# Will this change to a Trainium2 kernel pass its check?

The kernel runs 3 model parts in a row (bertl, mixerl, mpt1b) on the 8 cores of one Trainium2 chip. It is written with Tile and Bass and kept as a source tree under src/, which a build step joins into one file. The check builds it, runs it in the instruction-level simulator with the race detector on, and compares the outputs with a reference. The source before the change passes.

## The change

~~~diff
--- a/src/bertl/outproj.py
+++ b/src/bertl/outproj.py
@@ -36,7 +36,7 @@
     rows, pair = GROUPS[g][1], ROWS[g][3]
     x1T = a["x1T" + g]
     out = (lambda f: x1T[:, :, f, :]) if g == "A" else (lambda f: x1T[:, f, :])
-    for m in flip_rows(k, a["nrm" + g][:], rows, pair, out, a["cols0"], COL["g_a"], COL["b_a"], *normed):
+    for m in flip_rows(k, a["nrm" + g][:], rows, pair, [(slice(0, rows), out)], a["cols0"], COL["g_a"], COL["b_a"], *normed)[0]:
         s.ends(m, x1T, a.pairs[pair], a["cols0"])
     s.ends(s.pe.last(), a["nrm" + g], a["ident"])
 def first(k):
--- a/src/common/flip.py
+++ b/src/common/flip.py
@@ -1,28 +1,29 @@
 from src.common.ctx import ACT, ALU
-def flip_rows(k, src, rows, pair, out, cols, gain, bias, *after):
+def flip_rows(k, src, rows, pair, parts, cols, gain, bias, *after):
     nc, a, s = k.nc, k.a, k.s
-    marks = []
+    banks, full = [a.pairs[pair][:, half, : 4 * rows] for half in range(2)], []
     for half in range(2):
-        bank = a.pairs[pair][:, half, : 4 * rows]
         s.pe.wait(k.free[2 * pair + half], *after)
         for n in range(4):
             f = 4 * half + n
-            mm = nc.tensor.matmul(bank[:, n * rows : (n + 1) * rows], lhsT=src[:, f * 128 : (f + 1) * 128], rhs=a["ident"][:rows, :rows], start=True, stop=True)
-        full = s.pe.mark(mm)
-        line = s.dve if half else s.act
-        line.wait(full)
-        for n in range(4):
-            f = 4 * half + n
-            g = cols[:, gain + f : gain + f + 1] if gain is not None else None
-            b = cols[:, bias + f : bias + f + 1] if bias is not None else None
-            dst, psum = out(f), bank[:, n * rows : (n + 1) * rows]
-            if len(dst.shape) > 2:
-                psum = psum.rearrange("p (c t) -> p c t", c=dst.shape[1])
-            if half:
-                inst = nc.vector.tensor_scalar(out=dst, in0=psum, scalar1=g, scalar2=b, op0=ALU.mult, op1=ALU.add)
-            else:
-                inst = nc.scalar.activation(out=dst, in_=psum, func=ACT.Identity, bias=b, scale=g)
-        k.free[2 * pair + half] = line.mark(inst)
-        marks.append(k.free[2 * pair + half])
+            mm = nc.tensor.matmul(banks[half][:, n * rows : (n + 1) * rows], lhsT=src[:, f * 128 : (f + 1) * 128], rhs=a["ident"][:rows, :rows], start=True, stop=True)
+        full.append(s.pe.mark(mm))
+    marks = []
+    for part, out in parts:
+        marks.append([])
+        for half, line in enumerate((s.act, s.dve)):
+            line.wait(full[half])
+            for n in range(4):
+                f = 4 * half + n
+                g, b = (cols[:, c + f : c + f + 1] for c in (gain, bias))
+                dst, psum = out(f), banks[half][:, n * rows + part.start : n * rows + part.stop]
+                if len(dst.shape) > 2:
+                    psum = psum.rearrange("p (c t) -> p c t", c=dst.shape[1])
+                if half:
+                    inst = nc.vector.tensor_scalar(out=dst, in0=psum, scalar1=g, scalar2=b, op0=ALU.mult, op1=ALU.add)
+                else:
+                    inst = nc.scalar.activation(out=dst, in_=psum, func=ACT.Identity, bias=b, scale=g)
+            k.free[2 * pair + half] = line.mark(inst)
+            marks[-1].append(k.free[2 * pair + half])
     return marks
 
--- a/src/mixerl/channelnorm.py
+++ b/src/mixerl/channelnorm.py
@@ -19,10 +19,12 @@
         s.ends(m, a["x1m"], a["ot"], a["y0A"], ln, a["n1"])
 def flip(k):
     a = k.a
+    parts = [(slice(0, 64), lambda f: a["n1T0"][:, f, :]), (slice(64, 96), lambda f: a["n1T1"][:, f, :])]
     with Section(k, "flip_c") as s:
-        marks = flip_rows(k, a["n1"][:], 96, 3, lambda f: a["n1T"][:, :, f, :], a["cols1"], COL["g_c0"], COL["b_c0"])
-        for m in marks:
-            s.ends(m, a["n1T"], a.pairs[3], a["cols1"])
+        marks = flip_rows(k, a["n1"][:], 96, 3, parts, a["cols1"], COL["g_c0"], COL["b_c0"])
+        for i in range(2):
+            for m in marks[i]:
+                s.ends(m, a[f"n1T{i}"], *([a.pairs[3], a["cols1"]] if i else []))
         s.ends(s.pe.last(), a["n1"], a["ident"])
 def keep(k):
     a = k.a
--- a/src/mixerl/plan.py
+++ b/src/mixerl/plan.py
@@ -14,11 +14,12 @@
     "h1": (189952, (128, 4, 128), BF, 3, 3),
     "o2": (190976, (128, 6, 128), BF, 3, 3),
     "n1": (196096, (96, 1024), BF, 3, 3),
-    "n1T": (206848, (128, 2, 8, 48), BF, 3, 4),
-    "alln0": (88576, (128, 8, 8, 48), BF, 3, 4),
-    "alln1": (94720, (128, 8, 8, 48), BF, 3, 4),
-    "mhid0": (109056, (128, 4, 3, 128), BF, 4, 4),
-    "mhid1": (112128, (128, 4, 3, 128), BF, 4, 4),
+    "n1T0": (206848, (128, 8, 64), BF, 3, 4),
+    "n1T1": (207872, (128, 8, 32), BF, 3, 4),
+    "alln0": (88576, (128, 8, 8, 64), BF, 3, 4),
+    "alln1": (96768, (128, 8, 8, 32), BF, 3, 4),
+    "mhid0": (109056, (128, 4, 4, 128), BF, 4, 4),
+    "mhid1": (113152, (128, 4, 2, 128), BF, 4, 4),
     "y1": (204800, (96, 1024), BF, 4, 5),
 }
 for _j, _at in enumerate((67584, 69632, 71680, 77824, 133632, 135680)):
--- a/src/schedule.py
+++ b/src/schedule.py
@@ -109,27 +109,32 @@
     with Link(k, "channels", 13, [a[n][:] for n in outs]) as link:
         channelnorm.flip(k)
         for c in range(2):
-            link.gather(a[f"alln{c}"][:], a["n1T"][:, c], "R p k t -> S p R k t", hold=True)
+            link.gather(a[f"alln{c}"][:], a[f"n1T{c}"][:], "R p k t -> S p R k t", hold=True)
         channelnorm.keep(k)
-        warm(k, 26, 0)
+        warm(k, 30, 0)
         for j in range(6, 10):
             send_part(k, link, f"rp{j}", f"part{j}")
-        mpt1b_loads.down(k)
         folds = iter(range(16))
+        def unit(name, n_folds):
+            if isinstance(name, tuple):
+                up(k, "cwu", f"alln{name[0]}", f"mhid{name[0]}", name[1], "mixerl")
+            else:
+                down(k, "cwd", f"mhid{name // 4}", name % 4, f"mpart{name}")
+                send_part(k, link, f"mrp{name}", f"mpart{name}")
+                copy_out(k, 0, name)
+            for _ in range(n_folds):
+                fold.fold(k, next(folds))
         for m in range(4):
-            up(k, "cwu", "alln0", "mhid0", m, "mixerl")
-            fold.fold(k, next(folds))
-        for j in range(6):
-            down(k, "cwd", f"mhid{j // 3}", j % 3, f"mpart{j}")
-            send_part(k, link, f"mrp{j}", f"mpart{j}")
-            for _ in range(3 if j < 4 else 0):
-                fold.fold(k, next(folds))
-            copy_out(k, 0, j)
-            for m in {0: (0, 1), 1: (2,), 2: (3,)}.get(j, ()):
-                up(k, "cwu", "alln1", "mhid1", m, "mixerl")
-            if j == 2:
-                secondnorm.add_up(k, "B", [6, 7, 8, 9])
+            unit((0, m), 1)
+        unit((1, 0), 1)
+        for j in range(4):
+            unit(j, 2)
+        for m in range(1, 4):
+            unit((1, m), 1)
+        secondnorm.add_up(k, "B", [6, 7, 8, 9])
         finish.begin(k, 0, [0, 1, 2])
+        unit(4, 0)
+        unit(5, 0)
         finish.finish(k, 0, [3], lambda made: norm.norm(k, made))
         norm.flip(k)
         link.gather(a["palln"][:], a["pnT"][:], "R p k t -> S p R k t", hold=True)
~~~

## Review

The diff removes mpt1b_loads.down(k) from the hunk at src/schedule.py line 109 and reorders units there. What does the schedule issue before, within and after the "channels" link, and where else does mpt1b_loads appear in these lines?

~~~text
$ cat -n src/schedule.py | sed -n '84,163p'
84	                residual.keep(k, "B")
85	                up(k, "wu", "allxB", "hidB", 0, "bertl")
86	        secondnorm.add_up(k, "A", [0, 1, 2, 3, 4], residual=True)
87	        up(k, "wu", "allxB", "hidB", 1, "bertl")
88	        secondnorm.add_up(k, "A", [5])
89	        secondnorm.second_norm(k, "A")
90	        tokennorm.norm(k)
91	        link.scatter(a["ht"][:], a["h"][:], "R (j q) (S c) -> S (R q) j c", S=8, q=16)
92	        for m in range(2, 4):
93	            up(k, "wu", "allxB", "hidB", m, "bertl")
94	        warm(k, 4, 0)
95	        for j in (6, 7):
96	            down(k, "wd", "hidB", j - 6, f"part{j}")
97	        warm(k, 14, 0)
98	        tokenmix.up(k)
99	        tokenmix.down(k)
100	        link.scatter(a["ot"][:], a["o2"][:], "R (S q) j c -> S (j q) (R c)", hold=True, S=8, q=16)
101	        rows_out(k, link, 0, 0, 6, a["y0A"][:])
102	        for j in (8, 9):
103	            down(k, "wd", "hidB", j - 6, f"part{j}")
104	        warm(k, 12, 0)
105	        channelnorm.norm(k)
106	def third_link(k):
107	    a = k.a
108	    outs = ("alln0", "alln1", *(f"mrp{j}" for j in range(6)), *(f"rp{j}" for j in range(6, 10)), "palln")
109	    with Link(k, "channels", 13, [a[n][:] for n in outs]) as link:
110	        channelnorm.flip(k)
111	        for c in range(2):
112	            link.gather(a[f"alln{c}"][:], a["n1T"][:, c], "R p k t -> S p R k t", hold=True)
113	        channelnorm.keep(k)
114	        warm(k, 26, 0)
115	        for j in range(6, 10):
116	            send_part(k, link, f"rp{j}", f"part{j}")
117	        mpt1b_loads.down(k)
118	        folds = iter(range(16))
119	        for m in range(4):
120	            up(k, "cwu", "alln0", "mhid0", m, "mixerl")
121	            fold.fold(k, next(folds))
122	        for j in range(6):
123	            down(k, "cwd", f"mhid{j // 3}", j % 3, f"mpart{j}")
124	            send_part(k, link, f"mrp{j}", f"mpart{j}")
125	            for _ in range(3 if j < 4 else 0):
126	                fold.fold(k, next(folds))
127	            copy_out(k, 0, j)
128	            for m in {0: (0, 1), 1: (2,), 2: (3,)}.get(j, ()):
129	                up(k, "cwu", "alln1", "mhid1", m, "mixerl")
130	            if j == 2:
131	                secondnorm.add_up(k, "B", [6, 7, 8, 9])
132	        finish.begin(k, 0, [0, 1, 2])
133	        finish.finish(k, 0, [3], lambda made: norm.norm(k, made))
134	        norm.flip(k)
135	        link.gather(a["palln"][:], a["pnT"][:], "R p k t -> S p R k t", hold=True)
136	def fourth_link(k):
137	    a = k.a
138	    every = [k.every[0][768:1280, :], k.every[1][:, :], k.every[2][:, :]]
139	    secondnorm.second_norm(k, "B")
140	    with Link(k, "mpt", 18, [a[f"prp{i}"][:] for i in range(8)] + every) as link:
141	        warm(k, 16, 0)
142	        for m in range(8):
143	            k.stream.drip()
144	            mlp.up(k, a[f"pwu{m // 4}"], a["palln"], a["phid"], m, None, 0, wm=m % 4)
145	            if m == 1:
146	                finish.finish(k, 1, [4, 5])
147	                rows_out(k, link, 0, 6, 10, a["y0B"][:])
148	                rows_out(k, link, 1, 0, 6, a["y1"][:])
149	        copies = iter([*((0, j) for j in range(6, 10)), *((1, j) for j in range(6))])
150	        for i, (g, n) in enumerate(mpt1b.PIECES):
151	            for _ in range(2 if i < 5 else 0):
152	                copy_out(k, *next(copies))
153	            mlp.down(k, a[f"pwd{n}"], a["phid"], g, a[f"ppart{i}"])
154	            link.scatter(a[f"prp{i}"][:], a[f"ppart{i}"][:], "R (S x) n -> S (R x) n", S=8)
155	            if i >= mpt1b.LAG:
156	                finish_piece(k, link, i - mpt1b.LAG)
157	        for i in range(len(mpt1b.PIECES) - mpt1b.LAG, len(mpt1b.PIECES)):
158	            finish_piece(k, link, i)
159	def finish_piece(k, link, i):
160	    g, n = mpt1b.PIECES[i]
161	    mpt1b_finish.finish(k, i)
162	    send_piece(k, link, g, n, k.a[f"y2_{i}"])
163	    if n >= 2:
~~~

These lines show mpt1b_loads.down(k) at line 117 ahead of all folds, and fourth_link reading a pwd tile at line 153. With the call gone, who requests the pwd loads, and where are mhid, alln and n1T named across the tree?

~~~text
$ grep -rnE 'pwd|mpt1b_loads|mhid|alln|n1T|"y1"|drip|flip_rows' src
src/mpt1b/norm.py:6:    x, ln = a["y1"], a["ln6"]
src/mpt1b/plan.py:3:    "palln": (127488, (128, 8, 8, 32), BF, 4, 5),
src/mpt1b/plan.py:11:    PLAN[f"pwd{_i}"] = (_at, (128, 8, 512), BF, 4, 5)
src/mpt1b/finish.py:9:        nc.tensor.matmul(bank, lhsT=odd, rhs=a["y1"][:64, n % 2 * 512 : n % 2 * 512 + 512], start=True, stop=False)
src/mpt1b/finish.py:14:        s.ends(full, a["ident"], a["y1"], a["s16"], a[f"prp{i}"])
src/mpt1b/loads.py:6:        k.stream.later(k.a[f"pwd{i}"], k.ins["mpt1b_w_down"], 512 * i)
src/bertl/outproj.py:4:from src.common.flip import flip_rows
src/bertl/outproj.py:39:    for m in flip_rows(k, a["nrm" + g][:], rows, pair, out, a["cols0"], COL["g_a"], COL["b_a"], *normed):
src/schedule.py:20:from src.mpt1b import loads as mpt1b_loads
src/schedule.py:42:    k.stream.drip()
src/schedule.py:46:    k.stream.drip()
src/schedule.py:70:        mpt1b_loads.up(k)
src/schedule.py:108:    outs = ("alln0", "alln1", *(f"mrp{j}" for j in range(6)), *(f"rp{j}" for j in range(6, 10)), "palln")
src/schedule.py:112:            link.gather(a[f"alln{c}"][:], a["n1T"][:, c], "R p k t -> S p R k t", hold=True)
src/schedule.py:117:        mpt1b_loads.down(k)
src/schedule.py:120:            up(k, "cwu", "alln0", "mhid0", m, "mixerl")
src/schedule.py:123:            down(k, "cwd", f"mhid{j // 3}", j % 3, f"mpart{j}")
src/schedule.py:129:                up(k, "cwu", "alln1", "mhid1", m, "mixerl")
src/schedule.py:135:        link.gather(a["palln"][:], a["pnT"][:], "R p k t -> S p R k t", hold=True)
src/schedule.py:143:            k.stream.drip()
src/schedule.py:144:            mlp.up(k, a[f"pwu{m // 4}"], a["palln"], a["phid"], m, None, 0, wm=m % 4)
src/schedule.py:148:                rows_out(k, link, 1, 0, 6, a["y1"][:])
src/schedule.py:153:            mlp.down(k, a[f"pwd{n}"], a["phid"], g, a[f"ppart{i}"])
src/common/flip.py:2:def flip_rows(k, src, rows, pair, out, cols, gain, bias, *after):
src/common/stream.py:42:    def drip(self, n=1):
src/mixerl/channelnorm.py:3:from src.common.flip import flip_rows
src/mixerl/channelnorm.py:23:        marks = flip_rows(k, a["n1"][:], 96, 3, lambda f: a["n1T"][:, :, f, :], a["cols1"], COL["g_c0"], COL["b_c0"])
src/mixerl/channelnorm.py:25:            s.ends(m, a["n1T"], a.pairs[3], a["cols1"])
src/mixerl/plan.py:17:    "n1T": (206848, (128, 2, 8, 48), BF, 3, 4),
src/mixerl/plan.py:18:    "alln0": (88576, (128, 8, 8, 48), BF, 3, 4),
src/mixerl/plan.py:19:    "alln1": (94720, (128, 8, 8, 48), BF, 3, 4),
src/mixerl/plan.py:20:    "mhid0": (109056, (128, 4, 3, 128), BF, 4, 4),
src/mixerl/plan.py:21:    "mhid1": (112128, (128, 4, 3, 128), BF, 4, 4),
src/mixerl/plan.py:22:    "y1": (204800, (96, 1024), BF, 4, 5),
src/mixerl/finish.py:26:            m = s.dve.mark(nc.vector.tensor_tensor(out=a["y1"][rows, c], in0=a.pairs[pair][rows, n, :], in1=a["x1m"][rows, c], op=ALU.add))
src/mixerl/finish.py:29:        s.ends(then(marks) if then else m, a["y1"])
~~~

The grep over src/ shows one request line for pwd, src/mpt1b/loads.py:6, and the down call stands at src/schedule.py:117 alone. Does that line sit in down or in the up function called at src/schedule.py:70, and does down have another caller inside the file?

~~~text
$ grep -rnE . src/mpt1b/loads.py
1:def up(k):
2:    for i in range(2):
3:        k.stream.later(k.a[f"pwu{i}"], k.ins["mpt1b_w_up"], 512 * i)
4:def down(k):
5:    for i in range(4):
6:        k.stream.later(k.a[f"pwd{i}"], k.ins["mpt1b_w_down"], 512 * i)
~~~

The same grep places the drip method at src/common/stream.py:42, and k.stream.later is what src/mpt1b/loads.py:6 calls. How does the stream queue a load, when does drip issue it, and does anything else drain the queue?

~~~text
$ cat -n src/common/stream.py | sed -n '1,75p'
1	HEAD, BODY, DRIP = 12, 4, 2
2	class Stream:
3	    def __init__(self, k):
4	        self.k, self.n, self.ring, self.waiting = k, 0, None, []
5	        self.rings = {n: [k.tc.alloc_semaphore(f"load{n}_{i}") for i in range(n)] for n in (HEAD, BODY, DRIP)}
6	        self.turns = dict.fromkeys(self.rings, 0)
7	        self.gate_sem, self.gates = k.tc.alloc_semaphore("gate"), 0
8	        self.use(HEAD)
9	    def use(self, ring):
10	        self.ring = ring
11	    def _next(self, ring, n=1):
12	        at = self.turns[ring]
13	        self.turns[ring] += n
14	        return [(at + i) % ring for i in range(n)]
15	    def load(self, tensor, parts, queue=None):
16	        k = self.k
17	        sem = self.rings[self.ring][self._next(self.ring)[0]]
18	        self.n += 1
19	        with k.tc.tile_critical(name=f"load{self.n}", done={(sem, 16 * len(parts)): [tensor[:]]}):
20	            for out, src in parts:
21	                (queue or k.nc.sync).dma_start(out=out, in_=src).then_inc(sem, 16)
22	    def _pieces(self, tensor, src, c0):
23	        kt, m = tensor.shape[1], tensor.shape[2]
24	        rows = src[:, c0 : c0 + m].rearrange("(k p) m -> p k m", p=128)
25	        step = max(1, 1024 // m)
26	        return [(tensor[:, i : i + step, :], rows[:, i : i + step, :]) for i in range(0, kt, step)]
27	    def weight(self, tensor, src, c0=0):
28	        k, ring, pieces = self.k, self.rings[self.ring], self._pieces(tensor, src, c0)
29	        counts, done = [0] * len(ring), {}
30	        self.n += 1
31	        with k.tc.tile_critical(name=f"load{self.n}", done=done):
32	            for r, (out, rows) in zip(self._next(self.ring, len(pieces)), pieces):
33	                if counts[r]:
34	                    k.nc.sync.wait_ge(ring[r], counts[r])
35	                k.nc.sync.dma_start(out=out, in_=rows).then_inc(ring[r], 16)
36	                counts[r] += 16
37	            done.update({(ring[r], c): [tensor[:]] for r, c in enumerate(counts) if c})
38	    def row(self, tensor, src):
39	        self.load(tensor, [(tensor[:], src[:].unsqueeze(0).broadcast_to(list(tensor.shape)))])
40	    def later(self, tensor, src, c0=0):
41	        self.waiting += [(tensor, *piece) for piece in self._pieces(tensor, src, c0)]
42	    def drip(self, n=1):
43	        k = self.k
44	        for tensor, out, src in self.waiting[:n]:
45	            sem = self.rings[DRIP][self._next(DRIP)[0]]
46	            self.n += 1
47	            self.gates += 1
48	            with k.tc.tile_critical(name=f"load{self.n}", done={(sem, 16): [tensor[:]]}):
49	                k.nc.tensor.nop().then_inc(self.gate_sem, 1)
50	                k.nc.sync.wait_ge(self.gate_sem, self.gates)
51	                k.nc.sync.dma_start(out=out, in_=src).then_inc(sem, 16)
52	        del self.waiting[:n]
~~~

src/mpt1b/loads.py:6 is in down, line 70 calls only up, and drip issues nothing but what later queued. So pwd0 to pwd3 appear to lose their load. What do the helpers at src/schedule.py:42 and 46 do, and what do up and down assume about the waiting queue?

~~~text
$ cat -n src/schedule.py | sed -n '22,83p'
22	def run(tc, ins, outs):
23	    k = Ctx(tc, ins, outs)
24	    k.a = Arena(tc.nc, plan_of([plan.PLAN, bertl_plan.PLAN, mixerl_plan.PLAN, mpt1b_plan.PLAN]))
25	    k.sems, k.stream = Sems(tc), stream.Stream(k)
26	    k.every = [tc.nc.dram_tensor(f"every{i}", list(o.shape), BF) for i, o in enumerate(outs)]
27	    with tc.manual_schedule():
28	        tc.nc.scalar.preload_act_table_set("natural_log_exp_and_others")
29	        bertl_loads.head(k)
30	        consts.matrices(k)
31	        k.pid = tc.nc.sync.partition_id()
32	        bertl_loads.own_rows(k)
33	        k.stream.use(stream.BODY)
34	        bertl_loads.rest(k)
35	        bertl_loads.vectors(k, "vecs1", mixerl.VECS)
36	        mixerl_loads.weights(k)
37	        first_link(k)
38	        second_link(k)
39	        third_link(k)
40	        fourth_link(k)
41	def up(k, w, x, hid, m, layer):
42	    k.stream.drip()
43	    cols, col = ("cols0", bertl.COL["b_up"]) if layer == "bertl" else ("cols1", mixerl.COL["b_c0up"])
44	    mlp.up(k, k.a[w], k.a[x], k.a[hid], m, k.a[cols], col)
45	def down(k, w, hid, j, part):
46	    k.stream.drip()
47	    mlp.down(k, k.a[w], k.a[hid], j, k.a[part])
48	def send_part(k, link, dst, src):
49	    link.scatter(k.a[dst][:], k.a[src][:], "R (S q) n -> S (R q) n", S=8)
50	def first_link(k):
51	    a = k.a
52	    with Link(k, "attention", 4, [a[n][:] for n in ("recvA", "recvB", "allxA0", "allxA1")]) as link:
53	        residual.residual(k)
54	        residual.biases(k)
55	        attention(k)
56	        link.scatter(a["recvA"][:], a["mixA"][:], "R p S t -> S p R t")
57	        k.nc.scalar.preload_act_table_set("gelu_apprx_tanh_and_others")
58	        link.scatter(a["recvB"][:], a["mixB"][:], "R p S t -> S p R t")
59	        warm(k, 8, 0)
60	        outproj.first(k)
61	        consts.columns(k, "vecs1", "cols1", 0)
62	        warm(k, 24, 0)
63	        for c in range(2):
64	            link.gather(a[f"allxA{c}"][:], a["x1TA"][:, c], "R p k t -> S p R k t", hold=c == 0)
65	def second_link(k):
66	    a = k.a
67	    outs = [a[n][:] for n in ("allxB", *(f"rp{j}" for j in range(6)), "ht", "ot")]
68	    with Link(k, "tokens", 10, [*outs, k.every[0][0:768, :]]) as link:
69	        outproj.norm_b(k)
70	        mpt1b_loads.up(k)
71	        for m in range(4):
72	            up(k, "wu", "allxA0", "hidA0", m, "bertl")
73	        outproj.flip_b(k)
74	        link.gather(a["allxB"][:], a["x1TB"][:], "R p k t -> S p R k t")
75	        residual.keep(k, "A")
76	        for j in range(6):
77	            down(k, "wd", f"hidA{j // 3}", j % 3, f"part{j}")
78	            if j == 0:
79	                up(k, "wu", "allxA1", "hidA1", 0, "bertl")
80	            send_part(k, link, f"rp{j}", f"part{j}")
81	            if j < 3:
82	                up(k, "wu", "allxA1", "hidA1", j + 1, "bertl")
83	            if j == 2:
~~~

Only src/mpt1b/loads.py:6 named pwd as a load target, but a name can be built from parts. Does any other line of src/ take mpt1b_w_down, call later, weight or load, or reach the waiting queue of the stream?

~~~text
$ grep -rnE 'w_down|\.later\(|\.weight\(|stream\.load\(|\.waiting|loads\.|PIECES|LAG|finish\.(begin|finish)|memset' src
src/mpt1b/config.py:2:LAG = 3
src/mpt1b/config.py:3:PIECES = [(g, n) for g in range(2) for n in range(4)]
src/mpt1b/finish.py:2:from src.mpt1b.config import PIECES
src/mpt1b/finish.py:5:    g, n = PIECES[i]
src/mpt1b/loads.py:3:        k.stream.later(k.a[f"pwu{i}"], k.ins["mpt1b_w_up"], 512 * i)
src/mpt1b/loads.py:6:        k.stream.later(k.a[f"pwd{i}"], k.ins["mpt1b_w_down"], 512 * i)
src/bertl/probs.py:3:LAG = 2
src/bertl/probs.py:48:    for i in range(len(steps) + LAG):
src/bertl/probs.py:51:        if i >= LAG:
src/bertl/probs.py:52:            c, r = steps[i - LAG]
src/bertl/probs.py:53:            add(k, c, r, *made[i - LAG])
src/bertl/loads.py:6:        loads.append((k.a[vecs][at : at + n, :], k.ins[name][:].rearrange("(n p) -> n p", p=128)))
src/bertl/loads.py:8:    k.stream.load(k.a[vecs], loads, queue)
src/bertl/loads.py:26:        k.stream.load(xo, [(xo[16 * i : 16 * i + 16, :], k.ins["bertl_x"][bass.ds(k.pid * 16 + 128 * j, 16), :]) for i, j in enumerate(tiles)])
src/bertl/loads.py:30:    stream.weight(a["wo"], ins["bertl_w_o"])
src/bertl/loads.py:33:    stream.weight(a["wu"], ins["bertl_w_up"])
src/bertl/loads.py:34:    stream.weight(a["wd"], ins["bertl_w_down"])
src/schedule.py:29:        bertl_loads.head(k)
src/schedule.py:32:        bertl_loads.own_rows(k)
src/schedule.py:34:        bertl_loads.rest(k)
src/schedule.py:35:        bertl_loads.vectors(k, "vecs1", mixerl.VECS)
src/schedule.py:36:        mixerl_loads.weights(k)
src/schedule.py:70:        mpt1b_loads.up(k)
src/schedule.py:117:        mpt1b_loads.down(k)
src/schedule.py:132:        finish.begin(k, 0, [0, 1, 2])
src/schedule.py:133:        finish.finish(k, 0, [3], lambda made: norm.norm(k, made))
src/schedule.py:146:                finish.finish(k, 1, [4, 5])
src/schedule.py:150:        for i, (g, n) in enumerate(mpt1b.PIECES):
src/schedule.py:155:            if i >= mpt1b.LAG:
src/schedule.py:156:                finish_piece(k, link, i - mpt1b.LAG)
src/schedule.py:157:        for i in range(len(mpt1b.PIECES) - mpt1b.LAG, len(mpt1b.PIECES)):
src/schedule.py:160:    g, n = mpt1b.PIECES[i]
src/schedule.py:161:    mpt1b_finish.finish(k, i)
src/common/stream.py:4:        self.k, self.n, self.ring, self.waiting = k, 0, None, []
src/common/stream.py:41:        self.waiting += [(tensor, *piece) for piece in self._pieces(tensor, src, c0)]
src/common/stream.py:44:        for tensor, out, src in self.waiting[:n]:
src/common/stream.py:52:        del self.waiting[:n]
src/common/consts.py:6:        z = s.pool.mark(nc.gpsimd.memset(a["ident"][:], 0.0))
src/common/consts.py:17:            zeros = s.pool.mark(nc.gpsimd.memset(ap, value))
src/common/consts.py:19:        nc.vector.memset(a["ones"][:], 1.0)
(45 lines in all)
~~~

No other printed line loads from mpt1b_w_down, the one other later call (src/mpt1b/loads.py:3) queues pwu, and the printed lines that reach waiting are the stream's own: pwd0 to pwd3 appear to lose every writer. Open hazards: the unwritten read at src/schedule.py:153, the new byte layout, the token order of mrp parts, flip counts, reused slots. What memory do pwd tiles hold, and who else lies there?

~~~text
$ grep -rnE . src/mpt1b/plan.py
1:from src.common.ctx import BF, F32
2:PLAN = {
3:    "palln": (127488, (128, 8, 8, 32), BF, 4, 5),
4:    "fold0": (137728, (128, 512), F32, 4, 4),
5:    "fold1": (139776, (128, 512), F32, 4, 4),
6:    "phid": (96768, (128, 8, 2, 128), BF, 5, 5),
7:    "pn": (117248, (96, 1024), BF, 5, 5),
8:    "pnT": (119296, (128, 8, 32), BF, 5, 5),
9:}
10:for _i, _at in enumerate((187904, 196096, 51200, 59392)):
11:    PLAN[f"pwd{_i}"] = (_at, (128, 8, 512), BF, 4, 5)
12:for _i in range(2):
13:    PLAN[f"pwu{_i}"] = (150016 + 16384 * _i, (128, 16, 512), BF, 2, 5)
14:for _i in range(8):
15:    PLAN[f"prp{_i}"] = (100864 + 1024 * _i, (128, 512), BF, 5, 5)
16:    PLAN[f"ppart{_i}"] = (109056 + 1024 * _i, (128, 512), BF, 5, 5)
17:    PLAN[f"y2_{_i}"] = (67584 + 1024 * _i, (16, 512), BF, 5, 5)
~~~

The pwd plan entries carry an address, a shape, a dtype and steps, but no load, so the question is what a tile without a writer meets. How does Arena, built at src/schedule.py:24, place tiles, and what does mlp.down read?

~~~text
$ grep -rnE 'class Arena|def plan_of|class Section|def ends|tile_from|alloc|free_tile|release|start=|def (up|down|begin|finish|scatter|gather)\(' src
src/mpt1b/norm.py:19:                mm = nc.tensor.matmul(bank[:, n * 64 : (n + 1) * 64], lhsT=a["pn"][:64, f : f + 128], rhs=a["ident"][:64, :64], start=True, stop=True)
src/mpt1b/finish.py:3:def finish(k, i):
src/mpt1b/finish.py:9:        nc.tensor.matmul(bank, lhsT=odd, rhs=a["y1"][:64, n % 2 * 512 : n % 2 * 512 + 512], start=True, stop=False)
src/mpt1b/finish.py:10:        full = s.pe.mark(nc.tensor.matmul(bank, lhsT=a["s16"][:], rhs=a[f"prp{i}"][:], start=False, stop=True))
src/mpt1b/loads.py:1:def up(k):
src/mpt1b/loads.py:4:def down(k):
src/bertl/secondnorm.py:16:                mm = nc.tensor.matmul(bank, lhsT=lhsT, rhs=a[src][:, c], start=start, stop=src == f"rp{tiles[-1]}")
src/bertl/inproj.py:14:            mm = nc.tensor.matmul(bank[:, n * 128 : (n + 1) * 128], lhsT=x[:, f::8], rhs=a["ident"][:], start=True, stop=True)
src/bertl/inproj.py:36:            mm = nc.tensor.matmul(bank, lhsT=a[w][:, n, :], rhs=a[f"xT{b}"][:, n, c0 : c0 + 320], start=n == 0, stop=n == 7)
src/bertl/inproj.py:61:                mm = nc.tensor.matmul(bank[:, t * 128 : (t + 1) * 128], lhsT=lhsT, rhs=a["wv"][:, f, :], start=f == 0, stop=f == 7)
src/bertl/probs.py:15:        mm = nc.tensor.matmul(a.pairs[i][:, h, :w], lhsT=a[f"k{h}"][:, keys], rhs=a[f"q{h}"][:, cols], start=True, stop=True)
src/bertl/probs.py:27:        mm = nc.tensor.matmul(a.bank(bank + h)[:, :w], lhsT=lhsT, rhs=a[f"p{slot}"][:, h, :w], start=r == 0, stop=r == 4)
src/bertl/outproj.py:12:            mm = nc.tensor.matmul(bank, lhsT=a["recv" + g][:, r, :], rhs=a["wo"][:, r, n * 512 : (n + 1) * 512], start=r == 0, stop=r == 7)
src/bertl/attention.py:8:    s.dve.wait(s.pe.mark(nc.tensor.matmul(out, lhsT=a["vecs0"][:], rhs=a["ident"][:22, :22], start=True, stop=True)))
src/bertl/attention.py:16:        k.nc.tensor.matmul(a.bank(6).rearrange("p (a b) -> p a b", a=4), lhsT=a["ones"][:], rhs=rhs, start=True, stop=True)
src/bertl/scores.py:15:                mm = nc.tensor.matmul(out, lhsT=lhsT, rhs=rhs, start=True, stop=True)
src/bertl/scores.py:33:        mm = nc.tensor.matmul(a.bank(i)[:, t * 128 : (t + 1) * 128], lhsT=a["nm"][:, 5 * b + i0 + t, :], rhs=a["ident"][:], start=True, stop=True)
src/schedule.py:41:def up(k, w, x, hid, m, layer):
src/schedule.py:45:def down(k, w, hid, j, part):
src/common/flip.py:10:            mm = nc.tensor.matmul(bank[:, n * rows : (n + 1) * rows], lhsT=src[:, f * 128 : (f + 1) * 128], rhs=a["ident"][:rows, :rows], start=True, stop=True)
src/common/warm.py:8:            mm = nc.tensor.matmul(out, lhsT=a["ones"][:], rhs=rhs, start=True, stop=True)
src/common/section.py:20:        self.sets = [{n: tc.alloc_semaphore(f"{n}_{i}") for n in names} for i in range(3)]
src/common/section.py:25:class Section:
src/common/section.py:39:    def ends(self, mark, *tensors):
src/common/arena.py:5:def plan_of(layers):
src/common/arena.py:26:class Arena:
src/common/arena.py:30:        self.pairs = [nc.alloc_psum_tensor(f"pair{i}", [128, 2, 512], F32) for i in range(4)]
src/common/arena.py:34:            self.placed[name] = self.nc.alloc_sbuf_tensor_at(name, list(shape), dt, offset=BASE + off)
src/common/stream.py:5:        self.rings = {n: [k.tc.alloc_semaphore(f"load{n}_{i}") for i in range(n)] for n in (HEAD, BODY, DRIP)}
src/common/stream.py:7:        self.gate_sem, self.gates = k.tc.alloc_semaphore("gate"), 0
src/common/mlp.py:6:def up(k, w, x, hid, m, cols, col, wm=None):
src/common/mlp.py:14:            mm = nc.tensor.matmul(bank, lhsT=w[:, f, wm * 128 : (wm + 1) * 128], rhs=x[:, :, f, :], start=f == 0, stop=f == kt - 1)
src/common/mlp.py:22:def down(k, w, hid, j, part):
src/common/mlp.py:30:                mm = nc.tensor.matmul(bank, lhsT=hid[:, f, j, :], rhs=w[:, f, n * 512 : (n + 1) * 512], start=f == 0, stop=f == kt - 1)
src/common/consts.py:36:        m = s.pe.mark(nc.tensor.matmul(out, lhsT=a[vecs][:], rhs=a["ident"][:at, :at], start=True, stop=True))
src/common/exchange.py:20:    def scatter(self, out, in_, pattern, hold=False, **sizes):
src/common/exchange.py:22:    def gather(self, out, in_, pattern, hold=False, **sizes):
src/mixerl/tokenmix.py:4:def up(k):
src/mixerl/tokenmix.py:10:                mm = nc.tensor.matmul(bank, lhsT=a["wtu"][:, j, m * 128 : (m + 1) * 128], rhs=a["ht"][:, j, :], start=j == 0, stop=j == TILES - 1)
src/mixerl/tokenmix.py:16:def down(k):
(44 lines in all)
~~~

pwd0 to pwd3 sit at 187904, 196096, 51200 and 59392 in steps 4 to 5, and src/common/mlp.py:30 reads w in a matmul. Addresses are fixed through src/common/arena.py:34. How are tiles sharing bytes checked or tracked, and which object does a lookup return?

~~~text
$ cat -n src/common/arena.py | sed -n '1,50p'
1	from src.common.ctx import BF, F32
2	BASE = 16512
3	SIZE = 212800
4	BYTES = {BF: 2, F32: 4}
5	def plan_of(layers):
6	    plan = {}
7	    for rows in layers:
8	        for name, row in rows.items():
9	            assert name not in plan, name
10	            plan[name] = row
11	    return plan
12	def check(plan):
13	    spans = []
14	    for name, (off, shape, dt, first, last) in plan.items():
15	        size = BYTES[dt]
16	        for n in shape[1:]:
17	            size *= n
18	        assert off % 32 == 0 and off + size <= SIZE, (name, off, size)
19	        spans.append((off, off + size, first, last, name))
20	    spans.sort()
21	    for i, (lo, hi, first, last, name) in enumerate(spans):
22	        for lo2, hi2, first2, last2, name2 in spans[i + 1 :]:
23	            if lo2 >= hi:
24	                break
25	            assert last < first2 or last2 < first, f"{name} [{lo}, {hi}) and {name2} [{lo2}, {hi2}) share bytes in one phase"
26	class Arena:
27	    def __init__(self, nc, plan):
28	        check(plan)
29	        self.nc, self.plan, self.placed = nc, plan, {}
30	        self.pairs = [nc.alloc_psum_tensor(f"pair{i}", [128, 2, 512], F32) for i in range(4)]
31	    def __getitem__(self, name):
32	        if name not in self.placed:
33	            off, shape, dt, _, _ = self.plan[name]
34	            self.placed[name] = self.nc.alloc_sbuf_tensor_at(name, list(shape), dt, offset=BASE + off)
35	        return self.placed[name]
36	    def bank(self, i):
37	        return self.pairs[i // 2][:, i % 2, :]
~~~

The simulator decides what an unwritten pwd tile meets: a reported bad read, or silently stale values. Which library lines deal with reads of unwritten or reused SBUF?

~~~text
$ grep -rnE 'uninit|unwritten|never written|not written|stale|another tensor|read before|before.{0,20}written' lib/concourse
(library or docs, not printed)
~~~

src/common/arena.py:34 gives raw tensors at fixed offsets. The grep pointed to lib/concourse/timeline_sim.py:176, a flag for uninitialised reads that is on by default. What does the simulator count as such a read: only bytes without any write, or also bytes last written through another tensor sharing the address?

~~~text
$ grep -rnE 'ninitiali[sz]ed.{0,40}read|read.{0,40}ninitiali[sz]ed|another tensor|other tensor|owner.{0,30}(read|byte)|clobber.{0,30}read|bad read|last written by|check_aliased|now holds' lib/concourse
(library or docs, not printed)
~~~

The one remaining question on the consumer side is whether mlp.down reads the pwd tile with only ordering by tensor, or waits on a count that no load will now reach. Which waits and which declared reads does src/common/mlp.py set around line 30?

~~~text
$ cat -n src/common/mlp.py | sed -n '1,42p'
1	from src.common.ctx import ACT
2	from src.common.section import Section
3	def _pair(k):
4	    k.unit = (k.unit + 1) % 2
5	    return k.unit
6	def up(k, w, x, hid, m, cols, col, wm=None):
7	    nc, a = k.nc, k.a
8	    i = _pair(k)
9	    wm = m if wm is None else wm
10	    kt, n = x.shape[2], 8 * x.shape[3]
11	    with Section(k, "up") as s:
12	        bank = a.pairs[i][:, 0, :n]
13	        for f in range(kt):
14	            mm = nc.tensor.matmul(bank, lhsT=w[:, f, wm * 128 : (wm + 1) * 128], rhs=x[:, :, f, :], start=f == 0, stop=f == kt - 1)
15	        full = s.pe.mark(mm)
16	        s.act.wait(full)
17	        out = hid[:, m].rearrange("p j (r q) -> p r j q", q=16)
18	        b = cols[:, col + m : col + m + 1] if cols is not None else 0.0
19	        e = s.act.mark(nc.scalar.activation(out=out, in_=bank.rearrange("p (r j q) -> p r j q", r=8, q=16), func=ACT.Gelu_apprx_tanh, bias=b))
20	        s.ends(full, w, x)
21	        s.ends(e, a.pairs[i], hid, *([cols] if cols is not None else []))
22	def down(k, w, hid, j, part):
23	    nc, a = k.nc, k.a
24	    i = _pair(k)
25	    kt = hid.shape[1]
26	    with Section(k, "down") as s:
27	        for n in range(part.shape[1] // 512):
28	            bank = a.pairs[i][:, n, :]
29	            for f in range(kt):
30	                mm = nc.tensor.matmul(bank, lhsT=hid[:, f, j, :], rhs=w[:, f, n * 512 : (n + 1) * 512], start=f == 0, stop=f == kt - 1)
31	            full = s.pe.mark(mm)
32	            out = part[:, n * 512 : (n + 1) * 512]
33	            s.act.wait(full)
34	            s.ends(s.act.mark(nc.scalar.copy(out=out, in_=bank)), a.pairs[i], part)
35	        s.ends(full, w, hid)
~~~

src/common/mlp.py:30 reads w directly and the lines show no wait of its own on a load. The stub lib/concourse/bass_interp_rust.pyi:462 says that the uninitialised-read check, on by default, raises for unwritten bytes and for bytes holding another tensor. Does the changed kernel stop at the first read of pwd0 by the matmul?

## Verdict

1. The change splits n1T, alln and mhid into token tiles 0-3 and 4-5, reorders the mixer work, and drops mpt1b_loads.down(k) from src/schedule.py:117.
2. Before, that call put the pieces of pwd0 to pwd3 in the waiting queue (src/mpt1b/loads.py:4-6, src/common/stream.py:40-41), and the drip calls issued them: 14 in up and down of the third link (src/schedule.py:42, 46), the other two in fourth_link (line 143).
3. Now nothing queues them: a grep over src/ shows no other load from mpt1b_w_down and no other later call than the one for pwu. With an empty queue, drip issues nothing and raises nothing (src/common/stream.py:44).
4. src/schedule.py:150-153 still passes pwd0 to pwd3 to mlp.down, whose matmul reads them (src/common/mlp.py:30). Their addresses (src/mpt1b/plan.py:10-11) include bytes of the earlier n1 at 196096. The simulator's check, when on as it is by default and where the tensor is not exempted by name, raises where a read such as this matmul's finds bytes not written, or written last through a different tensor.
5. Layout is closed: n1T1 ends at 207872 + 512 = 208384, the old end 206848 + 1536; alln1 at 96768 + 4096 = 100864, the old 94720 + 6144; mhid1 at 113152 + 2048 = 115200, the old 112128 + 3072.
6. Token order is closed: src/common/mlp.py:17 groups hid by j, then (r q), so the parts remain token tiles.
7. Open: Section and Link semaphores, PSUM order around finish.begin; their code was not read. They weigh less than the lost load.

Forecast: bad read.

## The check

~~~text
tile_stack_bertl_mixerl_mpt1b.py: 40 modules, 1295 lines
E   concourse.bass_interp.WorkerFailure: Worker process crashed during simulation: 1 (exit code 1), 2 (exit code 1), 3 (exit code 1), 4 (exit code 1), 5 (exit code 1), 6 (exit code 1), 7 (exit code 1), 8 (exit code 1)
E   Worker 1 raised RuntimeError: Attempt to read data for sbuf tensor timed_kernel/pwd0_3146 (id: 156) accessed memory that's potentially conflicting with
E     - timed_kernel/h_1768 (debug: Some(OpDebugInfo(OpDebugInfoData { op_name: None, tensorizer_id: None, filename: Some("tile_stack_bertl_mixerl_mpt1b.py"), lineno: Some(356), bass_funcname: Some("common_arena__Arena.__getitem__"), kernel_name: Some("test_tile_stack_bertl_mixerl_mpt1b:timed_kernel"), 
E    [len(self.mem_ids) = 175]
E   caused by RuntimeError: in instruction I-3150: OpDebugInfo(OpDebugInfoData { op_name: None, tensorizer_id: None, filename: Some("tile_stack_bertl_mixerl_mpt1b.py"), lineno: Some(802), bass_funcname: Some("common_mlp__down"), kernel_name: Some("test_tile_stack_bertl_mixerl_mpt1b:timed_kernel"), 
E   (The other workers' errors are in this exception's `raised`, and on stderr.)
1 failed
~~~

## Finding the cause

The run stopped as forecast: mlp.down read pwd0, over bytes last written through h. If the down request returns, its pieces land at 187904, 196096, 51200 and 59392. Which tiles of the plans lie in those bytes, and with which first and last steps?

~~~text
$ grep -rnE '\([0-9]+, \(|PLAN\[|enumerate\(|_at|_i in' src/bertl/plan.py
3:    "part": (4384, (128, 10, 2, 2), F32, 0, 1),
4:    "bv": (4544, (128, 128), BF, 0, 0),
5:    "wo": (34816, (128, 8, 1024), BF, 0, 1),
6:    "hi": (34816, (96, 1024), BF, 2, 3),
7:    "lo": (36864, (96, 1024), BF, 2, 3),
8:    "hidB": (38912, (128, 4, 4, 128), BF, 3, 3),
9:    "wu": (51200, (128, 8, 512), BF, 0, 3),
10:    "wd": (59392, (128, 4, 1024), BF, 0, 3),
11:    "recvA": (86016, (128, 8, 96), BF, 0, 1),
12:    "recvB": (87552, (128, 8, 64), BF, 0, 1),
13:    "y0B": (86016, (64, 1024), BF, 4, 5),
14:    "allxA0": (88576, (128, 8, 8, 48), BF, 0, 2),
15:    "allxA1": (94720, (128, 8, 8, 48), BF, 0, 2),
16:    "allxB": (100864, (128, 8, 8, 64), BF, 1, 3),
17:    "xT0": (129536, (128, 8, 640), BF, 0, 0),
18:    "xT1": (139776, (128, 8, 640), BF, 0, 0),
19:    "s": (133632, (128, 1024), F32, 1, 2),
20:    "t": (137728, (128, 1024), F32, 1, 3),
21:    "s2": (141824, (128, 1024), F32, 1, 4),
22:    "x1TA": (145920, (128, 2, 8, 48), BF, 1, 1),
23:    "t2": (145920, (128, 1024), F32, 2, 4),
24:    "wq": (150016, (128, 8, 128), BF, 0, 0),
25:    "wk": (152064, (128, 8, 128), BF, 0, 0),
26:    "wv": (154112, (128, 8, 128), BF, 0, 0),
27:    "q0": (156160, (128, 1280), BF, 0, 1),
28:    "q1": (158720, (128, 1280), BF, 0, 1),
29:    "k0": (161280, (128, 1280), BF, 0, 1),
30:    "k1": (163840, (128, 1280), BF, 0, 1),
31:    "v": (168960, (128, 10, 256), BF, 0, 1),
32:    "nm": (174080, (128, 10, 128), BF, 0, 1),
33:    "mixA": (176640, (128, 8, 96), BF, 0, 1),
34:    "mixB": (178176, (128, 8, 64), BF, 0, 1),
35:    "xbA": (183808, (96, 1024), F32, 0, 1),
36:    "xbB": (187904, (64, 1024), F32, 0, 1),
37:    "xoA": (192000, (96, 1024), BF, 0, 0),
38:    "xoB": (194048, (64, 1024), BF, 0, 0),
39:    "nrmB": (192000, (64, 1024), BF, 1, 2),
40:    "nrmA": (196096, (96, 1024), BF, 1, 1),
41:    "r_bab": (198144, (96, 1024), F32, 0, 2),
42:    "x1TB": (202240, (128, 8, 64), BF, 2, 2),
(54 lines in all)
~~~

The message names h, and the lines of src/mixerl/plan.py known so far are the ones in the diff. Which mixerl tiles overlap 187904 to 204288 or 51200 to 67584, and is any of them still used in the reordered third link?

~~~text
$ cat -n src/mixerl/plan.py | sed -n '1,50p'
1	from src.common.ctx import BF, F32
2	PLAN = {
3	    "wtu": (6144, (128, 6, 512), BF, 0, 4),
4	    "wtd": (12288, (128, 4, 768), BF, 0, 4),
5	    "cwu": (18432, (128, 8, 512), BF, 0, 4),
6	    "cwd": (26624, (128, 4, 1024), BF, 0, 4),
7	    "r_gt": (79872, (96, 1024), BF, 0, 4),
8	    "r_bt": (81920, (96, 1024), BF, 0, 4),
9	    "r_bcd": (83968, (96, 1024), BF, 0, 4),
10	    "ht": (4544, (128, 6, 128), BF, 1, 3),
11	    "ot": (194048, (96, 1024), BF, 1, 3),
12	    "x1m": (183808, (96, 1024), F32, 3, 4),
13	    "h": (187904, (96, 1024), BF, 3, 3),
14	    "h1": (189952, (128, 4, 128), BF, 3, 3),
15	    "o2": (190976, (128, 6, 128), BF, 3, 3),
16	    "n1": (196096, (96, 1024), BF, 3, 3),
17	    "n1T0": (206848, (128, 8, 64), BF, 3, 4),
18	    "n1T1": (207872, (128, 8, 32), BF, 3, 4),
19	    "alln0": (88576, (128, 8, 8, 64), BF, 3, 4),
20	    "alln1": (96768, (128, 8, 8, 32), BF, 3, 4),
21	    "mhid0": (109056, (128, 4, 4, 128), BF, 4, 4),
22	    "mhid1": (113152, (128, 4, 2, 128), BF, 4, 4),
23	    "y1": (204800, (96, 1024), BF, 4, 5),
24	}
25	for _j, _at in enumerate((67584, 69632, 71680, 77824, 133632, 135680)):
26	    PLAN[f"mpart{_j}"] = (115200 + 2048 * _j, (128, 1024), BF, 4, 4)
27	    PLAN[f"mrp{_j}"] = (_at, (128, 1024), BF, 3, 4)
~~~

The kernel now holds the changed schedule, and a restored request must fit the new order of units. In the changed src/schedule.py, where does each drip fall relative to the last reads of the tiles under pwd0 to pwd3?

~~~text
$ cat -n src/schedule.py | sed -n '104,160p'
104	        warm(k, 12, 0)
105	        channelnorm.norm(k)
106	def third_link(k):
107	    a = k.a
108	    outs = ("alln0", "alln1", *(f"mrp{j}" for j in range(6)), *(f"rp{j}" for j in range(6, 10)), "palln")
109	    with Link(k, "channels", 13, [a[n][:] for n in outs]) as link:
110	        channelnorm.flip(k)
111	        for c in range(2):
112	            link.gather(a[f"alln{c}"][:], a[f"n1T{c}"][:], "R p k t -> S p R k t", hold=True)
113	        channelnorm.keep(k)
114	        warm(k, 30, 0)
115	        for j in range(6, 10):
116	            send_part(k, link, f"rp{j}", f"part{j}")
117	        folds = iter(range(16))
118	        def unit(name, n_folds):
119	            if isinstance(name, tuple):
120	                up(k, "cwu", f"alln{name[0]}", f"mhid{name[0]}", name[1], "mixerl")
121	            else:
122	                down(k, "cwd", f"mhid{name // 4}", name % 4, f"mpart{name}")
123	                send_part(k, link, f"mrp{name}", f"mpart{name}")
124	                copy_out(k, 0, name)
125	            for _ in range(n_folds):
126	                fold.fold(k, next(folds))
127	        for m in range(4):
128	            unit((0, m), 1)
129	        unit((1, 0), 1)
130	        for j in range(4):
131	            unit(j, 2)
132	        for m in range(1, 4):
133	            unit((1, m), 1)
134	        secondnorm.add_up(k, "B", [6, 7, 8, 9])
135	        finish.begin(k, 0, [0, 1, 2])
136	        unit(4, 0)
137	        unit(5, 0)
138	        finish.finish(k, 0, [3], lambda made: norm.norm(k, made))
139	        norm.flip(k)
140	        link.gather(a["palln"][:], a["pnT"][:], "R p k t -> S p R k t", hold=True)
141	def fourth_link(k):
142	    a = k.a
143	    every = [k.every[0][768:1280, :], k.every[1][:, :], k.every[2][:, :]]
144	    secondnorm.second_norm(k, "B")
145	    with Link(k, "mpt", 18, [a[f"prp{i}"][:] for i in range(8)] + every) as link:
146	        warm(k, 16, 0)
147	        for m in range(8):
148	            k.stream.drip()
149	            mlp.up(k, a[f"pwu{m // 4}"], a["palln"], a["phid"], m, None, 0, wm=m % 4)
150	            if m == 1:
151	                finish.finish(k, 1, [4, 5])
152	                rows_out(k, link, 0, 6, 10, a["y0B"][:])
153	                rows_out(k, link, 1, 0, 6, a["y1"][:])
154	        copies = iter([*((0, j) for j in range(6, 10)), *((1, j) for j in range(6))])
155	        for i, (g, n) in enumerate(mpt1b.PIECES):
156	            for _ in range(2 if i < 5 else 0):
157	                copy_out(k, *next(copies))
158	            mlp.down(k, a[f"pwd{n}"], a["phid"], g, a[f"ppart{i}"])
159	            link.scatter(a[f"prp{i}"][:], a[f"ppart{i}"][:], "R (S x) n -> S (R x) n", S=8)
160	            if i >= mpt1b.LAG:
~~~

The plans place wu, wd, h, h1, o2, ot and n1 under pwd0 to pwd3 with last step 3, and the other tiles there end earlier, so the old request point after the rp loop fits. Left open is finish.begin ahead of units 4 and 5. Which PSUM pairs does the mixerl finish hold across those units?

~~~text
$ grep -rnE . src/mixerl/finish.py
1:from src.common.ctx import ALU
2:from src.common.section import Section
3:PARTS = ((range(0, 4), slice(0, 64), 2), (range(4, 6), slice(64, 96), 2))
4:def add_up(k, part, tiles):
5:    nc, a, s = k.nc, k.a, k.s
6:    every, rows, pair = PARTS[part]
7:    marks = []
8:    for n in range(2):
9:        for j in tiles:
10:            bank, rhs = a.pairs[pair][rows, n, :], a[f"mrp{j}"][:, n * 512 : (n + 1) * 512]
11:            mm = nc.tensor.matmul(bank, lhsT=a["selA"][:, j, rows], rhs=rhs, start=j == every[0], stop=j == every[-1])
12:        marks.append(s.pe.mark(mm))
13:    s.ends(marks[1], a["selA"], *(a[f"mrp{j}"] for j in tiles))
14:    return marks
15:def begin(k, part, tiles):
16:    with Section(k, f"begin_m{part}") as s:
17:        s.ends(add_up(k, part, tiles)[1], k.a.pairs[PARTS[part][2]])
18:def finish(k, part, tiles, then=None):
19:    nc, a = k.nc, k.a
20:    _, rows, pair = PARTS[part]
21:    with Section(k, f"finish_m{part}") as s:
22:        made, marks = add_up(k, part, tiles), []
23:        for n in range(2):
24:            c = slice(n * 512, (n + 1) * 512)
25:            s.dve.wait(made[n])
26:            m = s.dve.mark(nc.vector.tensor_tensor(out=a["y1"][rows, c], in0=a.pairs[pair][rows, n, :], in1=a["x1m"][rows, c], op=ALU.add))
27:            marks.append(m)
28:        s.ends(m, a["x1m"], a.pairs[pair])
29:        s.ends(then(marks) if then else m, a["y1"])
~~~

Units 4 and 5 reach PSUM through _pair, which gives pairs 0 and 1 by src/common/mlp.py:3-5. Beyond those, which other lines of src/ use a pair or a bank?

~~~text
$ grep -rnE 'pairs\[|a\.bank\(|k\.unit|k\.free' src
src/mpt1b/norm.py:16:            bank = a.pairs[2][:, half, :256]
src/mpt1b/norm.py:26:            s.ends(e, a["pnT"], a.pairs[2])
src/mpt1b/finish.py:7:        bank = a.bank(4 + i % 4)[:16]
src/mpt1b/finish.py:15:        s.ends(e, a[f"y2_{i}"], a.pairs[2 + i % 4 // 2])
src/bertl/secondnorm.py:13:            c, bank = slice(n * 512, (n + 1) * 512), a.pairs[pair][:rows, n, :]
src/bertl/secondnorm.py:18:        s.ends(m, a.pairs[pair], *(a[src] for _, src in parts))
src/bertl/secondnorm.py:33:            src = a.pairs[pair][:rows, n, :]
src/bertl/secondnorm.py:40:        src = a.pairs[pair][:rows].rearrange("p n c -> p (n c)") if g == "A" else a[sn][:rows]
src/bertl/secondnorm.py:42:        s.ends(m, a.pairs[pair], ln, a[tn], y0, a["r_gm"], a["r_bm"], *([a[sn]] if g == "B" else []))
src/bertl/inproj.py:10:        bank = a.bank(i)
src/bertl/inproj.py:11:        s.pe.wait(k.free[i])
src/bertl/inproj.py:19:            k.free[i] = s.dve.mark(nc.vector.tensor_copy(out=dst, in_=src))
src/bertl/inproj.py:22:            k.free[i] = s.act.mark(nc.scalar.copy(out=dst, in_=src))
src/bertl/inproj.py:23:        k.xt_ready[j].append(k.free[i])
src/bertl/inproj.py:33:        bank = a.bank(i)[:, :320]
src/bertl/inproj.py:34:        s.pe.wait(k.free[i], *(m for j in range(5 if c0 else 3) for m in k.xt_ready[5 * b + j]))
src/bertl/inproj.py:50:        k.free[i] = [k.qk_ready[b, 0], k.qk_ready[b, 1]]
src/bertl/inproj.py:56:        bank = a.bank(i)
src/bertl/inproj.py:57:        s.pe.wait(k.free[i], *(m for j in range(5) for m in k.xt_ready[5 * b + j]))
src/bertl/inproj.py:68:        k.free[i] = s.dve.mark(nc.vector.tensor_tensor(out=dst, in0=src, in1=bias, op=ALU.add))
src/bertl/inproj.py:69:        k.v_ready[b] = k.free[i]
src/bertl/probs.py:13:    s.pe.wait(k.free[2 * i], *(k.row_ready[5 * b + t] for t in range(t0, t0 + n)))
src/bertl/probs.py:15:        mm = nc.tensor.matmul(a.pairs[i][:, h, :w], lhsT=a[f"k{h}"][:, keys], rhs=a[f"q{h}"][:, cols], start=True, stop=True)
src/bertl/probs.py:17:    e = s.act.mark(nc.scalar.activation(out=a[f"p{slot}"][:, :, :w], in_=a.pairs[i][:, :, :w], func=ACT.Exp, scale=0.125))
src/bertl/probs.py:18:    k.free[2 * i] = k.free[2 * i + 1] = e
src/bertl/probs.py:24:    s.pe.wait(e, k.free[bank], k.free[bank + 1], k.v_ready[b])
src/bertl/probs.py:27:        mm = nc.tensor.matmul(a.bank(bank + h)[:, :w], lhsT=lhsT, rhs=a[f"p{slot}"][:, h, :w], start=r == 0, stop=r == 4)
src/bertl/probs.py:33:    b0, b1, ls, rec = a.bank(bank)[:, :w], a.bank(bank + 1)[:, :w], a["ls"][:, :w], a["rec"][:, :w]
src/bertl/probs.py:44:        k.free[bank + h] = k.rec_free = s.dve.mark(nc.vector.tensor_tensor(out=out[hp], in0=i0, in1=i1, op=ALU.mult))
src/bertl/outproj.py:10:        bank = a.pairs[pair][:rows, n, :]
src/bertl/outproj.py:24:        m = s.dve.mark(nc.vector.tensor_tensor(out=a[sn][:rows, c], in0=a.pairs[pair][:rows, n, :], in1=a["xb" + g][:, c], op=ALU.add))
src/bertl/outproj.py:26:    k.free[2 * pair] = k.free[2 * pair + 1] = m
src/bertl/outproj.py:40:        s.ends(m, x1T, a.pairs[pair], a["cols0"])
src/bertl/outproj.py:47:        k.s.ends(m, k.a.pairs[ROWS["B"][3]])
src/bertl/outproj.py:52:        k.s.ends(m, k.a["nrmB"], k.a.pairs[ROWS["B"][3]])
src/bertl/attention.py:7:    out = a.bank(7)[:, :22]
src/bertl/attention.py:9:    k.free[7] = s.dve.mark(nc.vector.tensor_copy(out=a["cols0"][:], in_=out))
src/bertl/attention.py:10:    s.act.wait(k.free[7])
src/bertl/attention.py:11:    s.dve.wait(k.free[7])
src/bertl/attention.py:16:        k.nc.tensor.matmul(a.bank(6).rearrange("p (a b) -> p a b", a=4), lhsT=a["ones"][:], rhs=rhs, start=True, stop=True)
(75 lines in all)
~~~

src/mixerl/finish.py:3 puts both parts of the mixer sum in pair 2, which units 4 and 5 do not use, since src/common/mlp.py:3-5 gives them pairs 0 and 1. The remaining question is whether the restored request at its old place, before the first fold, fills pwd0 to pwd3 in time and the outputs agree.

The message names a read of pwd0 in down of mlp, over bytes last written through h. pwd0 and h both start at 187904 (src/mpt1b/plan.py:10-11, src/mixerl/plan.py:13), and h ends its plan at step 3. The load of pwd0 should have replaced those bytes. The change removed mpt1b_loads.down(k) from third_link in src/schedule.py, the one caller of src/mpt1b/loads.py:4-6, so no piece of pwd0 to pwd3 entered the waiting queue and drip issued none of them. The first mlp.down at src/schedule.py:158 therefore read h. With the call back, 4 tiles of 8 / 2 = 4 pieces make 16; the third link drips 8 + 6 = 14 of them, and the first two drips at line 148 issue the other two.

~~~diff
--- a/src/schedule.py
+++ b/src/schedule.py
@@ -114,6 +114,7 @@
         warm(k, 30, 0)
         for j in range(6, 10):
             send_part(k, link, f"rp{j}", f"part{j}")
+        mpt1b_loads.down(k)
         folds = iter(range(16))
         def unit(name, n_folds):
             if isinstance(name, tuple):
~~~

The check likely passes: all 16 pieces of pwd0 to pwd3 are issued before the first mlp.down of the fourth link, and the new split, unit order and flip marks stay as the change has them. The Section and Link semaphore code, not read, is the likeliest source of any further failure.

~~~text
tile_stack_bertl_mixerl_mpt1b.py: 40 modules, 1296 lines
Relative error of output 0 in the simulator: 3.111e-03
Relative error of output 1 in the simulator: 4.729e-03
Relative error of output 2 in the simulator: 5.478e-03
1 passed
~~~

## Why

The change removed mpt1b_loads.down(k) from third_link in src/schedule.py, the one call that put the pieces of pwd0 to pwd3 into the waiting list of src/common/stream.py. The drip calls stayed, but drip issues only what that list holds, so mlp.down in fourth_link read a pwd0 that nothing had loaded. pwd0 and h both start at 187904 in the plans, and the failing run named a read of pwd0 in common_mlp__down potentially conflicting with h. Putting that one line back before the folds, with the rest of the change kept, made the check pass, which isolates the cause.

In these runs the check passed when mpt1b_loads.down(k) had queued the pwd pieces for the later drip calls, and failed at the read of pwd0 when it had not.

Read before the verdict: src/schedule.py:84-163, src/common/stream.py:1-75, src/schedule.py:22-83, src/common/arena.py:1-50, src/common/mlp.py:1-42.
